# Will this change to a Trainium2 kernel pass its check?

The kernel runs 3 model parts in a row (w2v, aftf, olmo1) on the 8 cores of one Trainium2 chip. It is written with Tile and Bass and kept as a source tree under src/, which a build step joins into one file. The check builds it, runs it in the instruction-level simulator with the race detector on, and compares the outputs with a reference. The source before the change passes.

## The change

~~~diff
--- a/src/olmo1/down.py
+++ b/src/olmo1/down.py
@@ -12,10 +12,11 @@
         for r in range(4):
             nc.tensor.matmul(out, lhsT=sel[:, 96 - 32 * r : 224 - 32 * r], rhs=res[:, 4 * i + r, :], start=r == 0, stop=False)
         for j in range(8):
-            hid, dn, c = a[f"hid3_d{j // 2}"], a[f"dn{j // 2}"], 256 * (j % 2) + 128 * i
+            hid, c = a[f"hid3_d{j // 2}"], 256 * (j % 2) + 128 * i
             for r in range(8):
-                step = nc.tensor.matmul(out, lhsT=hid[:, r, c : c + 128], rhs=dn[:, r, j % 2, :], start=False, stop=j == 7 and r == 7)
-            s.last(s.pe, hid, dn)
+                dn = a[f"dn{j // 4}{r // 4}"]
+                step = nc.tensor.matmul(out, lhsT=hid[:, r, c : c + 128], rhs=dn[:, r % 4, j % 4, :], start=False, stop=j == 7 and r == 7)
+                s.last(s.pe, hid, dn)
         s.dve.wait(s.pe.tick(step))
         s.dve.tick(nc.vector.tensor_copy(y[:, :], out))
         s.last(s.pe, sel, res)
--- a/src/olmo1/gateup.py
+++ b/src/olmo1/gateup.py
@@ -3,13 +3,15 @@
 def quarter(K, q, loads=()):
     nc, a = K.nc, K.A
     z, hid = a["z3_d"], a[f"hid3_s{q}"]
-    names = (f"gate{q}", f"upw{q}")
+    half = q // 2
     with section(K, f"gateup{q}") as s:
         for j in range(2):
             ps, sg = a.pair[(2 * q + j) % 4], a[f"sg{j}"]
-            for i, w in enumerate(names):
+            for i, w in enumerate(("gate", "up")):
                 for c in range(16):
-                    lhsT = a[w][:, c // 8, c % 8, 128 * j : 128 * j + 128]
+                    piece = a[f"{w}{half}{c // 8}"]
+                    lhsT = piece[:, c % 8, :].rearrange("p (m j) -> p m j", j=4)[:, :, 2 * (q % 2) + j]
+                    s.last(s.pe, piece)
                     step = nc.tensor.matmul(ps[:, i, 0:256], lhsT=lhsT, rhs=z[:, :, 32 * c : 32 * c + 32], start=c == 0, stop=c == 15)
                 full = s.pe.tick(step)
                 if s.pe.n == 1:
@@ -20,6 +22,6 @@
             s.dve.wait(full, ready)
             done = s.dve.tick(nc.vector.tensor_tensor(out=hid[:, j, :], in0=sg[:, :], in1=ps[:, 1, 0:256], op=ALU.mult))
             s.free(done, a.pair[(2 * q + j) % 4], sg)
-        s.last(s.pe, z, *(a[w] for w in names))
+        s.last(s.pe, z)
         s.last(s.dve, hid)
 
--- a/src/olmo1/load.py
+++ b/src/olmo1/load.py
@@ -3,15 +3,19 @@
     nc.sync.dma_start(out=s[:, :].rearrange("p (h k) -> p h k", h=2), in_=K.ins["olmo1_g_m"][:].rearrange("(h p k) -> p h k", h=2, k=8))
 def cast(K):
     K.nc.gpsimd.tensor_copy(K.A["vec3"][:, :], K.A["vec3_b"][:, :])
-def gate_up(K, q):
-    c, loads = slice(256 * q, 256 * q + 256), []
-    for w, src in (("gate", "w_gate"), ("upw", "w_up")):
-        t = K.A[f"{w}{q}"]
-        for h in range(2):
-            rows = K.ins["olmo1_" + src][1024 * h : 1024 * h + 1024, c]
-            loads.append((t, t[:, h, :, :], rows.rearrange("(p k) n -> p k n", k=8)))
+def gate_up(K, *names):
+    loads = []
+    for n in names:
+        c, h, src = int(n[-2]), int(n[-1]), K.ins["olmo1_w_" + n[:-2]]
+        rows = src[1024 * h : 1024 * h + 1024, 512 * c : 512 * c + 512]
+        loads.append((K.A[n], K.A[n][:, :, :], rows.rearrange("(p k) n -> p k n", k=8)))
     return loads
-def down(K, q):
-    t, src = K.A[f"dn{q}"], K.ins["olmo1_w_down"][:, :].rearrange("(r j p) n -> p r j n", r=8, j=8)
-    return [(t, t[:, :, j, :], src[:, :, 2 * q + j, :]) for j in range(2)]
+def down(K, *names):
+    loads = []
+    for n in names:
+        c, r = int(n[-2]), int(n[-1])
+        rows = K.ins["olmo1_w_down"][:, :].rearrange("(r c p j) n -> p r c j n", r=8, c=2, j=4)[:, 4 * r : 4 * r + 4, c]
+        for i in range(4):
+            loads.append((K.A[n], K.A[n][:, i, :, :], rows[:, i]))
+    return loads
 
--- a/src/olmo1/plan.py
+++ b/src/olmo1/plan.py
@@ -1,22 +1,22 @@
 from src.common.types import BF16, F32
 KB = 1024
-GATE_AT = (0, 46, 86, 26)
-DOWN_AT = (70, 78, 181, 165)
+AT = {"gate00": 0, "gate01": 8, "up00": 46, "up01": 54, "gate10": 86, "gate11": 94, "up10": 16, "up11": 114}
+SINCE = {"gate10": 10, "gate11": 12, "up10": 11, "up11": 13}
+DOWN = {"dn00": (70, 13), "dn01": (78, 13), "dn10": (26, 15), "dn11": (165, 16)}
 PLAN = {
-    **{f"gate{i}": (GATE_AT[i] * KB, (128, 2, 8, 256), BF16, (2, 2, 12, 15)[i], (15, 16, 16, 16)[i]) for i in range(4)},
-    **{f"upw{i}": (GATE_AT[i] * KB + 8 * KB, (128, 2, 8, 256), BF16, (2, 2, 12, 15)[i], (15, 16, 16, 16)[i]) for i in range(4)},
-    **{f"dn{i}": (DOWN_AT[i] * KB, (128, 8, 2, 256), BF16, (13, 13, 14, 16)[i], 17) for i in range(4)},
+    **{n: (o * KB, (128, 8, 512), BF16, SINCE.get(n, 2), 15 if o < 16 else 16) for n, o in AT.items()},
+    **{n: (o * KB, (128, 4, 4, 256), BF16, since, 17) for n, (o, since) in DOWN.items()},
     "z3_s": (67 * KB, (128, 16, 32), BF16, 15, 16),
     "z3_d": (135 * KB, (128, 8, 512), BF16, 11, 16),
     "sel": (44 * KB, (32, 224), BF16, 14, 17),
     "sel_f": (45 * KB, (32, 224), F32, 14, 14),
-    "res3": (20 * KB, (32, 8, 256), BF16, 16, 17),
+    "y2c": (102 * KB, (32, 8, 256), BF16, 15, 16),
+    "res3": (122 * KB, (32, 8, 256), BF16, 15, 17),
     **{f"hid3_s{q}": ((62 + q) * KB, (128, 2, 256), BF16, 16, 17) for q in range(4)},
     **{f"hid3_d{q}": ((127, 156, 0, 8)[q] * KB, (128, 8, 512), BF16, 16, 17) for q in range(4)},
     "sg0": (193 * KB, (128, 256), F32, 16, 16),
     "sg1": (194 * KB, (128, 256), F32, 16, 16),
     **{f"y3_{i}": (66 * KB + 512 * i, (128, 256), BF16, 17, 17) for i in range(2)},
-    "y2c": (16 * KB, (32, 8, 256), BF16, 15, 17),
     "vec3": (197 * KB + 320, (128, 16), F32, 0, 15),
     "vec3_b": (197 * KB + 384, (128, 16), BF16, 0, 5),
 }
--- a/src/schedule.py
+++ b/src/schedule.py
@@ -52,7 +52,7 @@
         project.columns(K, A)
         gather(K, "hA_d", "hA_s")
         attend.steps(K, both, 4)
-        mlp.run(K, A, range(4), loads=olmo1_load.gate_up(K, 0) + olmo1_load.gate_up(K, 1))
+        mlp.run(K, A, range(4), loads=olmo1_load.gate_up(K, "gate00", "gate01", "up00", "up01"))
         mlp.run(K, A, downs=range(4))
         scatter(K, "pA_d0", "pA_s0")
         mlp.run(K, A, downs=range(4, 8))
@@ -85,7 +85,7 @@
         stores.send_stripes(K, a["y0_root"], w2v.A.stripes, a["yA"])
         mlp.run(K, B, downs=(0, 1, 2, 3))
     with exchange.round_of(K, 3, "p2_0_d0", "p2_0_d1", "z3_d"):
-        mlp.run(K, C, range(4), range(4), loads=olmo1_load.down(K, 0) + olmo1_load.down(K, 1))
+        mlp.run(K, C, range(4), range(4), loads=olmo1_load.gate_up(K, "gate10", "up10", "up11") + olmo1_load.down(K, "dn00", "dn01"))
         scatter(K, "p2_0_d0", "p2_0_s0")
         mlp.run(K, C, downs=range(4, 8))
         scatter(K, "p2_0_d1", "p2_0_s1")
@@ -98,12 +98,13 @@
         mlp.run(K, B, downs=(6, 7))
         mlp.run(K, D, downs=range(8))
         z3()
+        load_(K, "olmo1_late", olmo1_load.gate_up(K, "gate11") + olmo1_load.down(K, "dn10"))
     with exchange.round_of(K, 7, "hid3_d0", "hid3_d1", "pB_d0", "pB_d1", "p2_1_d0", "p2_1_d1", "res3"):
-        gateup.quarter(K, 0, olmo1_load.gate_up(K, 2) + olmo1_load.gate_up(K, 3))
+        gateup.quarter(K, 0)
         gather(K, "hid3_d0", "hid3_s0")
         scatter(K, "pB_d0", "pB_s0")
         scatter(K, "pB_d1", "pB_s1")
-        gateup.quarter(K, 1, olmo1_load.down(K, 2) + olmo1_load.down(K, 3))
+        gateup.quarter(K, 1, olmo1_load.down(K, "dn11"))
         gather(K, "hid3_d1", "hid3_s1")
         scatter(K, "p2_1_d0", "p2_1_s0")
         scatter(K, "p2_1_d1", "p2_1_s1")
~~~

## Review

The diff replaces the per-quarter gate, upw and dn tiles by pieces of the same size that are cut differently, moves loads between sections and adds a load_ named olmo1_late. This read of src/schedule.py is to find out in which order sections, loads and rounds stand.

~~~text
$ cat -n src/schedule.py | sed -n '1,80p'
1	from src.aftf import enter, mix, near
2	from src.aftf import groups as aftf_groups
3	from src.aftf import load as aftf_load
4	from src.aftf import plan as aftf_plan
5	from src.common import arena, consts, exchange, finish, mlp, project, stores, warm
6	from src.common.context import Kernel
7	from src.olmo1 import down, gateup
8	from src.olmo1 import enter as olmo1_enter
9	from src.olmo1 import load as olmo1_load
10	from src.olmo1 import plan as olmo1_plan
11	from src.w2v import attend, load, qkv
12	from src.w2v import enter as w2v_enter
13	from src.w2v import config as w2v
14	from src.w2v import plan as w2v_plan
15	from src.w2v.groups import GROUP
16	PLAN = {**consts.PLAN, **w2v_plan.PLAN, **aftf_plan.PLAN, **olmo1_plan.PLAN}
17	def run(tc, ins, outs):
18	    nc = tc.nc
19	    with nc.sbuf_tensor("arena", [128, arena.SIZE // 4], arena.F32) as slab:
20	        K = Kernel(tc, ins, outs, arena.Arena(nc, slab, PLAN))
21	        with tc.manual_schedule():
22	            stages(K)
23	def stages(K):
24	    a, load_ = K.A, K.stream.issue
25	    A, B, (C, D), P = GROUP["A"], GROUP["B"], aftf_groups.STRIPES, aftf_groups.PROJECT
26	    load_(K, "first", load.first(K))
27	    K.read_rank()
28	    load.norm_vectors(K)
29	    consts.make(K)
30	    load_(K, "heads", load.entered(K) + load.heads(K) + aftf_load.positions(K) + load.kept(K))
31	    load.other_vectors(K)
32	    with exchange.round_of(K, 6, "h0_1", "mixA_d", "mixB_d", "hA_d", "pA_d0", "pA_d1"):
33	        load.cast(K, 0, 16)
34	        w2v_enter.run(K)
35	        gather(K, "h0_1", "h0_s")
36	        load.biases(K)
37	        load.cast(K, 16, 39)
38	        near.weigh(K)
39	        qkv.run(K, 0)
40	        near.flip(K)
41	        load.residual(K)
42	        qkv.run(K, 1, load.second(K) + aftf_load.early(K))
43	        aftf_load.vectors(K)
44	        olmo1_load.vectors(K)
45	        aftf_load.biases(K)
46	        both = attend.Attend(K, (w2v.A, w2v.B))
47	        attend.steps(K, both, 12)
48	        scatter(K, "mixA_d", "mixA_s")
49	        attend.steps(K, both, 4)
50	        project.matmuls(K, A)
51	        project.norm(K, A)
52	        project.columns(K, A)
53	        gather(K, "hA_d", "hA_s")
54	        attend.steps(K, both, 4)
55	        mlp.run(K, A, range(4), loads=olmo1_load.gate_up(K, 0) + olmo1_load.gate_up(K, 1))
56	        mlp.run(K, A, downs=range(4))
57	        scatter(K, "pA_d0", "pA_s0")
58	        mlp.run(K, A, downs=range(4, 8))
59	        pA = scatter(K, "pA_d1", "pA_s1", later=True)
60	        attend.steps(K, both, 5)
61	        pA()
62	        scatter(K, "mixB_d", "mixB_s")
63	        aftf_load.cast(K)
64	        olmo1_load.cast(K)
65	    with exchange.round_of(K, 6, "x1_d", "hB_d", "mix2_d", "h2_d0", "h2_d1", "y0_root"):
66	        finish.run(K, A, ("stg2", 0))
67	        enter.run(K, a["yA"])
68	        project.matmuls(K, B)
69	        project.columns(K, aftf_groups.ENTER)
70	        x1 = gather(K, "x1_d", "x1_s", later=True)
71	        project.norm(K, B)
72	        project.columns(K, B)
73	        x1()
74	        gather(K, "hB_d", "hB_s")
75	        warm.run(K, 40)
76	        mix.run(K, aftf_load.late(K))
77	        scatter(K, "mix2_d", "mix2_s")
78	        mlp.run(K, B, range(3))
79	        project.matmuls(K, P)
80	        project.norm(K, P)
~~~

This read of the rest of src/schedule.py is to find out what surrounds z3, the new olmo1_late load and the two gateup quarters.

~~~text
$ cat -n src/schedule.py | sed -n '80,150p'
80	        project.norm(K, P)
81	        mlp.run(K, B, (3,))
82	        for p in (C, D):
83	            project.columns(K, p)
84	            gather(K, p.hd, p.h)
85	        stores.send_stripes(K, a["y0_root"], w2v.A.stripes, a["yA"])
86	        mlp.run(K, B, downs=(0, 1, 2, 3))
87	    with exchange.round_of(K, 3, "p2_0_d0", "p2_0_d1", "z3_d"):
88	        mlp.run(K, C, range(4), range(4), loads=olmo1_load.down(K, 0) + olmo1_load.down(K, 1))
89	        scatter(K, "p2_0_d0", "p2_0_s0")
90	        mlp.run(K, C, downs=range(4, 8))
91	        scatter(K, "p2_0_d1", "p2_0_s1")
92	        mlp.run(K, D, range(4))
93	        finish.run(K, C, ("stg2", 2))
94	        olmo1_enter.run(K, a["y2"])
95	        mlp.run(K, B, downs=(4, 5))
96	        olmo1_enter.columns(K)
97	        z3 = gather(K, "z3_d", "z3_s", later=True)
98	        mlp.run(K, B, downs=(6, 7))
99	        mlp.run(K, D, downs=range(8))
100	        z3()
101	    with exchange.round_of(K, 7, "hid3_d0", "hid3_d1", "pB_d0", "pB_d1", "p2_1_d0", "p2_1_d1", "res3"):
102	        gateup.quarter(K, 0, olmo1_load.gate_up(K, 2) + olmo1_load.gate_up(K, 3))
103	        gather(K, "hid3_d0", "hid3_s0")
104	        scatter(K, "pB_d0", "pB_s0")
105	        scatter(K, "pB_d1", "pB_s1")
106	        gateup.quarter(K, 1, olmo1_load.down(K, 2) + olmo1_load.down(K, 3))
107	        gather(K, "hid3_d1", "hid3_s1")
108	        scatter(K, "p2_1_d0", "p2_1_s0")
109	        scatter(K, "p2_1_d1", "p2_1_s1")
110	        scatter(K, "res3", "y2c")
111	        down.selector(K)
112	    with exchange.round_of(K, 6, "hid3_d2", "hid3_d3", "y0_root", "y1_root", "y2_root0", "y2_root1"):
113	        for q in (2, 3):
114	            gateup.quarter(K, q)
115	            gather(K, f"hid3_d{q}", f"hid3_s{q}")
116	        finish.run(K, B)
117	        finish.run(K, D)
118	        stores.send_stripes(K, a["y0_root"], w2v.B.stripes, a["yB"])
119	        stores.send_stripes(K, a["y1_root"], ((0, 1), (256, 1)), a["y2"])
120	        stores.store(K, 0, a["y0_root"])
121	        stores.store(K, 1, a["y1_root"])
122	        for i in range(2):
123	            down.run(K, i)
124	            stores.send_columns(K, a[f"y2_root{i}"], a[f"y3_{i}"])
125	    for i in range(2):
126	        stores.store(K, 2, a[f"y2_root{i}"], 128 * i)
127	def gather(K, dst, src, later=False):
128	    return exchange.gather(K, K.A[dst][:, :, :], K.A[src][:, :, :], later)
129	def scatter(K, dst, src, later=False):
130	    return exchange.scatter(K, K.A[dst][:, :, :], K.A[src][:, :, :], later)
~~~

This listing is to find out which files src holds, so that the plan, section and load code can be located.

~~~text
$ wc -l src/*
    1 src/NAME
    3 src/aftf/config.py
   14 src/aftf/enter.py
   10 src/aftf/groups.py
   24 src/aftf/load.py
   57 src/aftf/mix.py
   31 src/aftf/near.py
   37 src/aftf/plan.py
  206 src/build.py
   28 src/common/arena.py
   17 src/common/consts.py
   22 src/common/context.py
   40 src/common/exchange.py
   20 src/common/finish.py
   58 src/common/mlp.py
   17 src/common/norms.py
   49 src/common/project.py
   40 src/common/section.py
   11 src/common/stores.py
   26 src/common/stream.py
    5 src/common/types.py
    8 src/common/warm.py
    6 src/main.py
    2 src/olmo1/config.py
   22 src/olmo1/down.py
   35 src/olmo1/enter.py
   24 src/olmo1/gateup.py
   16 src/olmo1/load.py
   22 src/olmo1/plan.py
  130 src/schedule.py
    8 src/shards.py
  101 src/w2v/attend.py
   22 src/w2v/config.py
   69 src/w2v/enter.py
   10 src/w2v/groups.py
   41 src/w2v/load.py
   53 src/w2v/plan.py
   48 src/w2v/qkv.py
 1333 total
~~~

The lines showed that z3() closes round 3 at line 100, that gateup quarters 0 and 1 follow, and that src/common holds arena.py, section.py, stream.py and exchange.py. This read is to find out how the arena places tiles and checks overlap.

~~~text
$ cat -n src/common/arena.py | sed -n '1,28p'
1	from src.common.types import BF16, F32
2	SIZE = 207 * 1024
3	PAIRS = 4
4	def width(shape, dtype):
5	    n = 4 if dtype == F32 else 2
6	    for d in shape[1:]:
7	        n *= d
8	    return n
9	def check(plan):
10	    rows = [(o, o + width(s, t), a, b, n) for n, (o, s, t, a, b) in plan.items()]
11	    for i, (lo, hi, a, b, n) in enumerate(rows):
12	        assert hi <= SIZE and lo % 32 == 0, f"{n} ends at {hi}"
13	        for lo2, hi2, a2, b2, n2 in rows[:i]:
14	            assert hi <= lo2 or hi2 <= lo or b < a2 or b2 < a, f"{n} and {n2} share bytes in stages {max(a, a2)}..{min(b, b2)}"
15	class Arena:
16	    def __init__(self, nc, slab, plan):
17	        check(plan)
18	        base = nc.lookup_mloc(slab).addr
19	        self.t = {n: nc.alloc_sbuf_tensor_at(n, list(s), t, offset=base + o) for n, (o, s, t, _, _) in plan.items()}
20	        for name, shape in (("y0_root", [1280, 1024]), ("y1_root", [512, 1024]), ("y2_root0", [128, 2048]), ("y2_root1", [128, 2048])):
21	            self.t[name] = nc.dram_tensor(name, shape, BF16)
22	        self.pair = [nc.alloc_psum_tensor(f"pair{i}", [128, 2, 512], F32) for i in range(PAIRS)]
23	    def __getitem__(self, name):
24	        return self.t[name]
25	    def bank(self, i):
26	        return self.pair[i // 2][:, i % 2, :]
27	    def half(self, i):
28	        return self.pair[i // 2][:, i % 2, :].bitcast(BF16)
~~~

The arena lines showed that check() asserts when two tiles share bytes in overlapping stages, and that each tile of the plan is placed at the slab's base plus its plan offset. This read is to find out how a section tracks reads, last users and frees of a tile.

~~~text
$ cat -n src/common/section.py | sed -n '1,40p'
1	from contextlib import contextmanager
2	ENGINES = ("tensor", "scalar", "vector", "gpsimd")
3	def whole(t):
4	    return t[tuple(slice(None) for _ in t.shape)]
5	class Clock:
6	    def __init__(self, section, engine, sem):
7	        self.section, self.engine, self.sem, self.n, self.seen = section, engine, sem, 0, {}
8	    def tick(self, step):
9	        step.then_inc(self.sem, 1)
10	        self.n += 1
11	        return self, self.n
12	    def wait(self, *marks):
13	        for clock, n in marks:
14	            if clock.section is self.section and self.seen.get(clock, 0) < n:
15	                self.seen[clock] = n
16	                self.engine.wait_ge(clock.sem, n)
17	class Section:
18	    def __init__(self, nc, sems, done):
19	        self.done, self.at_end, self.loads = done, {}, {}
20	        self.sp = Clock(self, nc.sync, None)
21	        self.clocks = [Clock(self, getattr(nc, e), sem) for e, sem in zip(ENGINES, sems)]
22	        self.pe, self.act, self.dve, self.pool = self.clocks
23	    def free(self, mark, *tensors):
24	        self.done.setdefault((mark[0].sem, mark[1]), []).extend(map(whole, tensors))
25	    def last(self, clock, *tensors):
26	        for t in tensors:
27	            self.at_end[clock, t.name] = t
28	    def close(self):
29	        for (clock, _), t in self.at_end.items():
30	            self.free((clock, clock.n), t)
31	        for c in self.clocks:
32	            if c.n:
33	                self.done.setdefault((c.sem, c.n), [])
34	@contextmanager
35	def section(K, name):
36	    done = {}
37	    with K.nc.named_scope(name), K.tc.tile_critical(name=name, done=done):
38	        s = Section(K.nc, K.sems, done)
39	        yield s
40	        s.close()
~~~

The arena lines showed plan stages guarded by one assertion, nothing on semaphores. This read of src/common/stream.py is to find out what a load waits for.

~~~text
$ cat -n src/common/stream.py | sed -n '1,26p'
1	from src.common.section import section, whole
2	RING = 8
3	class Stream:
4	    def __init__(self, tc):
5	        self.ring = [tc.alloc_semaphore(f"load{i}") for i in range(RING)]
6	        self.turn = 0
7	    def put(self, K, s, loads, *marks):
8	        s.sp.wait(*marks)
9	        for tensor, dst, src in loads:
10	            sem = self.ring[self.turn % RING]
11	            n = s.loads.get(sem.num, 0)
12	            if self.turn >= RING:
13	                K.nc.sync.wait_ge(sem, n)
14	            s.loads[sem.num] = n + 16
15	            K.nc.sync.dma_start(out=dst, in_=src).then_inc(sem, 16)
16	            s.done.setdefault((sem, n + 16), []).append(whole(tensor))
17	            self.turn += 1
18	    def issue(self, K, name, loads):
19	        with section(K, "load_" + name) as s:
20	            self.put(K, s, loads)
21	def folded(K, name, src, k=8):
22	    t = K.A[name]
23	    return t, whole(t), K.ins[src][:, :].rearrange("(p k) n -> p k n", k=k)
24	def blocked(K, name, src):
25	    t = K.A[name]
26	    return t, whole(t), K.ins[src][:, :].rearrange("(k p) n -> p k n", p=128)
~~~

The stream lines showed a ring of eight semaphores, counts kept per section, and a wait on the sync engine before each reuse. This read of src/common/mlp.py is to find out where the loads argument is put and after which marks.

~~~text
$ cat -n src/common/mlp.py | sed -n '1,58p'
1	from src.common.section import section
2	from src.common.types import ACTF
3	def chunks(T):
4	    n = 8 if 8 * T <= 512 else 4
5	    return [(r, n) for r in range(0, 8, n)]
6	class Banks:
7	    def __init__(self, K, s):
8	        self.K, self.s, self.i, self.emptied = K, s, 0, []
9	    def take(self, n):
10	        self.s.pe.wait(*self.emptied[-2:-1] if self.i > 1 else ())
11	        self.i += 1
12	        return self.K.A.bank(6 + (self.i - 1) % 2)[:, 0:n]
13	    def give(self, mark):
14	        self.emptied.append(mark)
15	        return mark
16	def up(K, s, p, banks, tiles):
17	    nc, a, T = K.nc, K.A, p.T
18	    h, w, hid = a[p.hd], a[p.wup], a[p.hid]
19	    for j in tiles:
20	        for r0, nr in chunks(T):
21	            ps = banks.take(nr * T)
22	            for k in range(8):
23	                cols = h[:, r0 : r0 + nr, T * k : T * k + T]
24	                mm = nc.tensor.matmul(ps, lhsT=w[:, k, 128 * j : 128 * j + 128], rhs=cols, start=k == 0, stop=k == 7)
25	            s.act.wait(s.pe.tick(mm))
26	            b, out = a[p.vec][:, p.bup + j : p.bup + j + 1], hid[:, j, r0 * T : r0 * T + nr * T]
27	            s.last(s.pe, h, w)
28	            s.last(s.act, hid, a[p.vec], a.pair[3])
29	            banks.give(s.act.tick(nc.scalar.activation(out=out, in_=ps, func=ACTF.Gelu_apprx_tanh, bias=b)))
30	            yield
31	def down(K, s, p, banks, tiles):
32	    nc, a, T = K.nc, K.A, p.T
33	    w, hid = a[p.wdn], a[p.hid]
34	    s.pe.wait(*banks.emptied[-1:])
35	    for j in tiles:
36	        for r0, nr in chunks(T):
37	            ps = banks.take(nr * T)
38	            for k in range(4):
39	                mm = nc.tensor.matmul(ps, lhsT=w[:, k, 128 * j : 128 * j + 128], rhs=hid[:, k, r0 * T : r0 * T + nr * T], start=k == 0, stop=k == 3)
40	            e, copy = ((s.dve, nc.vector.tensor_copy), (s.act, nc.scalar.copy))[banks.i % 2]
41	            e.wait(s.pe.tick(mm))
42	            out = a[f"{p.ps}{j // 4}"]
43	            s.last(s.pe, w, hid)
44	            s.last(e, out, a.pair[3])
45	            banks.give(e.tick(copy(out[:, r0 : r0 + nr, T * (j % 4) : T * (j % 4) + T], ps.rearrange("p (s t) -> p s t", t=T))))
46	            yield
47	def run(K, p, ups=(), downs=(), beside=None, loads=()):
48	    a = K.A
49	    with section(K, f"mlp_{p.hid}_{len(ups)}{len(downs)}") as s:
50	        banks = Banks(K, s)
51	        if beside:
52	            beside.into(s, (4,))
53	        for other, steps in ((None, up(K, s, p, banks, ups)), (beside, down(K, s, p, banks, downs))):
54	            for _ in steps:
55	                if banks.i == 1:
56	                    K.stream.put(K, s, loads, (s.pe, 1))
57	                if other:
58	                    other.step()
~~~

The arena's check compares byte ranges and declared stages. This read of src/aftf/plan.py is to find out which tiles lie near the new offsets 16, 86, 94, 102, 114, 122, 26 and 165 KB and in which stages.

~~~text
$ cat -n src/aftf/plan.py | sed -n '1,37p'
1	from src.common.types import BF16, F32
2	KB = 1024
3	PLAN = {
4	    "pos": (42 * KB, (128, 4, 512), BF16, 0, 9),
5	    "nearT": (156 * KB + 256, (128, 1280), BF16, 0, 10),
6	    "wq2": (22 * KB, (128, 8, 128), BF16, 0, 10),
7	    "wk2": (24 * KB, (128, 8, 128), BF16, 0, 10),
8	    "wv2": (20 * KB, (128, 8, 128), BF16, 0, 10),
9	    "wup2": (26 * KB, (128, 8, 512), BF16, 0, 14),
10	    "wdn2": (34 * KB, (128, 4, 1024), BF16, 0, 14),
11	    "wo2": (70 * KB, (128, 8, 1024), BF16, 8, 12),
12	    "x1_s": (123 * KB + 512, (128, 8, 64), BF16, 8, 10),
13	    "x1_d": (135 * KB, (128, 8, 512), BF16, 7, 10),
14	    "heT": (62 * KB, (128, 512), BF16, 10, 10),
15	    "hvT": (63 * KB, (128, 512), BF16, 10, 10),
16	    "sig": (64 * KB, (128, 512), BF16, 10, 10),
17	    "heN": (65 * KB, (128, 4, 128), BF16, 10, 10),
18	    "hvN": (66 * KB, (128, 4, 128), BF16, 10, 10),
19	    "rden": (114 * KB, (128, 512), F32, 10, 10),
20	    "mix2_s": (119 * KB, (128, 8, 64), BF16, 10, 12),
21	    "mix2_d": (120 * KB, (128, 8, 64), BF16, 10, 12),
22	    "xC": (110 * KB, (64, 1024), F32, 8, 15),
23	    "zg2": (205 * KB, (64, 1024), BF16, 8, 15),
24	    **{f"h2_s{h}": (124 * KB + 512 + 512 * h, (128, 8, 32), BF16, 12, 14) for h in range(2)},
25	    **{f"h2_d{h}": ((127 + 4 * h) * KB, (128, 8, 256), BF16, 10, 14) for h in range(2)},
26	    **{f"hid2_{h}": ((155 + 2 * h) * KB, (128, 4, 256), BF16, 14, 14) for h in range(2)},
27	    **{f"p2_{h}_s{j}": ((165 + 8 * h + 2 * j) * KB, (128, 8, 128), BF16, 14, 15) for h in range(2) for j in range(2)},
28	    **{f"p2_{h}_d{j}": ((169 + 8 * h + 2 * j) * KB, (128, 8, 128), BF16, 10, 15) for h in range(2) for j in range(2)},
29	    "y2": (42 * KB, (64, 1024), BF16, 15, 17),
30	    "bo2": (199 * KB, (64, 1024), BF16, 5, 8),
31	    "bd2": (201 * KB, (64, 1024), BF16, 5, 15),
32	    "vec2": (197 * KB + 160, (128, 40), F32, 0, 15),
33	    "vec2_b": (198 * KB, (128, 40), BF16, 0, 7),
34	    "stg2": (197 * KB + 512, (128, 3, 16), F32, 4, 15),
35	    "negmax": (198 * KB + 512, (128, 8), F32, 0, 10),
36	    "bkrow": (198 * KB + 128, (1, 128), BF16, 0, 10),
37	}
~~~

This read of src/w2v/plan.py is to find out which tiles lie near the new offsets and in which stages.

~~~text
$ cat -n src/w2v/plan.py | sed -n '1,53p'
1	from src.common.types import BF16, F32
2	KB = 1024
3	PLAN = {
4	    **{f"xt{t}": ((46 + 2 * t) * KB, (128, 1024), BF16, 0, 0) for t in range(5)},
5	    "xe1": (56 * KB, (80, 1024), BF16, 0, 0),
6	    "h0_s": (58 * KB, (128, 8, 80), BF16, 0, 1),
7	    "h0_0": (0, (128, 8, 640), BF16, 0, 1),
8	    "h0_1": (10 * KB, (128, 8, 640), BF16, 0, 1),
9	    "wq1": (121 * KB, (128, 8, 128), BF16, 0, 1),
10	    "wk1": (123 * KB, (128, 8, 128), BF16, 0, 1),
11	    "wv1": (125 * KB, (128, 8, 128), BF16, 0, 1),
12	    "vT": (190 * KB, (128, 640), BF16, 1, 1),
13	    "qA": (135 * KB, (128, 512), BF16, 1, 6),
14	    "qB": (136 * KB, (128, 768), BF16, 1, 6),
15	    "kT": (137 * KB + 512, (128, 1280), BF16, 1, 6),
16	    "v": (140 * KB, (128, 10, 128), BF16, 1, 6),
17	    "p0": (142 * KB + 512, (128, 640), BF16, 2, 6),
18	    "p1": (142 * KB + 1792, (128, 640), BF16, 2, 6),
19	    "p2": (142 * KB + 3072, (128, 640), BF16, 2, 6),
20	    "p3": (142 * KB + 4352, (128, 640), BF16, 2, 6),
21	    **{f"pT{i}": ((181 * KB, 147 * KB + 512)[i // 2] + 4480 * (i % 2), (128, 5, 448), BF16, 2, 6) for i in range(4)},
22	    "wo1": (70 * KB, (128, 8, 1024), BF16, 0, 7),
23	    "wup1": (86 * KB, (128, 8, 512), BF16, 0, 9),
24	    "wdn1": (94 * KB, (128, 4, 1024), BF16, 0, 11),
25	    "xA": (102 * KB, (64, 1024), F32, 0, 8),
26	    "xB": (106 * KB, (96, 1024), F32, 0, 13),
27	    "xAb": (110 * KB, (64, 1024), BF16, 0, 1),
28	    "xBb": (112 * KB, (96, 1024), BF16, 0, 1),
29	    "mixA_s": (114 * KB, (128, 8, 64), BF16, 2, 4),
30	    "mixA_d": (115 * KB, (128, 8, 64), BF16, 0, 4),
31	    "mixB_s": (116 * KB, (128, 8, 96), BF16, 3, 7),
32	    "mixB_d": (117 * KB + 512, (128, 8, 96), BF16, 0, 7),
33	    "hA_s": (121 * KB, (128, 8, 64), BF16, 4, 6),
34	    "hB_s": (122 * KB, (128, 8, 96), BF16, 7, 9),
35	    "hA_d": (127 * KB, (128, 8, 512), BF16, 0, 6),
36	    "hB_d": (143 * KB, (128, 8, 768), BF16, 7, 9),
37	    "hidA": (159 * KB, (128, 4, 512), BF16, 6, 6),
38	    "hidB": (159 * KB, (128, 4, 768), BF16, 9, 11),
39	    **{f"pA_s{h}": (165 * KB + 4096 * h, (128, 8, 256), BF16, 6, 8) for h in range(2)},
40	    **{f"pA_d{h}": (173 * KB + 4096 * h, (128, 8, 256), BF16, 0, 8) for h in range(2)},
41	    **{f"pB_s{h}": (181 * KB + 6144 * h, (128, 8, 384), BF16, 11, 13) for h in range(2)},
42	    **{f"pB_d{h}": (143 * KB + 6144 * h, (128, 8, 384), BF16, 11, 13) for h in range(2)},
43	    "yA": (193 * KB, (64, 1024), BF16, 8, 10),
44	    "yB": (195 * KB, (96, 1024), BF16, 13, 14),
45	    "vec1_b": (199 * KB, (128, 40), BF16, 0, 1),
46	    "vec1": (197 * KB, (128, 40), F32, 0, 13),
47	    "bo1": (66 * KB, (96, 1024), BF16, 0, 1),
48	    "bd1": (68 * KB, (96, 1024), BF16, 0, 13),
49	    "st1": (62 * KB + 512, (128, 6, 16), F32, 0, 1),
50	    "stg1": (197 * KB + 768, (128, 2, 16), F32, 4, 13),
51	    "att1": (63 * KB, (128, 20, 4), F32, 2, 6),
52	    "zg": (64 * KB, (96, 1024), BF16, 4, 7),
53	}
~~~

Stages in the plan do not follow program order, since pB_d ends at 13 yet is used at schedule line 104. The section lines showed that a section is one tile_critical block with a done map of semaphore counts to tensors, and the mlp lines that loads are put after the first tensor-engine tick of the section. This grep is to find which docs lines describe critical sections and done maps.

~~~text
$ grep -rnE 'tile_critical|block_collective|shared_outs|alloc_sbuf_tensor_at|overlap' docs
(library or docs, not printed)
~~~

The plan lines gave offsets but not the users of each tile. This grep is to find the source lines that use y2c, res3, z3_s, xB, xC, mix2_s, x1_s and h2_s tiles by name.

~~~text
$ grep -rnE 'y2c|res3|z3_s|"(xA|xB|xC)"|mix2_|x1_s|h2_s|hB_s|wup2|wup1|wdn1|wo2|w[qkv]2|rden' src
src/olmo1/down.py:10:    sel, res, y, out = a["sel"], a["res3"], a[f"y3_{i}"], a.bank(4 + 2 * i)[:, 0:256]
src/olmo1/plan.py:9:    "z3_s": (67 * KB, (128, 16, 32), BF16, 15, 16),
src/olmo1/plan.py:13:    "res3": (20 * KB, (32, 8, 256), BF16, 16, 17),
src/olmo1/plan.py:19:    "y2c": (16 * KB, (32, 8, 256), BF16, 15, 17),
src/olmo1/enter.py:16:    z, z3, vec = a["zg2"], a["z3_s"], a["vec3"]
src/olmo1/enter.py:32:            step = nc.vector.tensor_copy(a["y2c"][:, 4 * h : 4 * h + 4, :].rearrange("p s n -> p (s n)"), a["y2"][0:32, :])
src/olmo1/enter.py:35:        s.last(s.dve, a["y2"], a["y2c"])
src/schedule.py:65:    with exchange.round_of(K, 6, "x1_d", "hB_d", "mix2_d", "h2_d0", "h2_d1", "y0_root"):
src/schedule.py:70:        x1 = gather(K, "x1_d", "x1_s", later=True)
src/schedule.py:74:        gather(K, "hB_d", "hB_s")
src/schedule.py:77:        scatter(K, "mix2_d", "mix2_s")
src/schedule.py:97:        z3 = gather(K, "z3_d", "z3_s", later=True)
src/schedule.py:101:    with exchange.round_of(K, 7, "hid3_d0", "hid3_d1", "pB_d0", "pB_d1", "p2_1_d0", "p2_1_d1", "res3"):
src/schedule.py:110:        scatter(K, "res3", "y2c")
src/aftf/mix.py:30:    heT, hvT, sig, heN, hvN, rden = (a[n] for n in ("heT", "hvT", "sig", "heN", "hvN", "rden"))
src/aftf/mix.py:32:        k, full = project(K, s, 0, "wk2", a["bkrow"][:, :])
src/aftf/mix.py:38:        v, full = project(K, s, 1, "wv2")
src/aftf/mix.py:42:        q, full = project(K, s, 2, "wq2")
src/aftf/mix.py:47:        s.dve.wait(s.dve.tick(nc.vector.reciprocal(rden[:, :], a.bank(4))), gate)
src/aftf/mix.py:48:        part = s.dve.tick(nc.vector.tensor_tensor(out=rden[:, :], in0=rden[:, :], in1=sig[:, :], op=ALU.mult))
src/aftf/mix.py:50:        dst = a["mix2_s"][:, :, :].rearrange("p s (h i) -> p h s i", h=2)
src/aftf/mix.py:53:            step = nc.vector.tensor_tensor(out=dst[:, h], in0=two(rden), in1=two(a.bank(5)), op=ALU.mult)
src/aftf/mix.py:55:        s.last(s.pe, a["x1_d"], a["wk2"], a["wv2"], a["wq2"], a["bkrow"], a["ones"], a["ident"], a["nearT"])
src/aftf/mix.py:56:        s.last(s.dve, heT, hvT, sig, heN, hvN, rden, a["mix2_s"], vec, m, *a.pair[0:3])
src/aftf/groups.py:3:ENTER = SimpleNamespace(T=MINE, at=0, z="zg2", h="x1_s", vec="vec2", gain=GA, bias=BA, banks=(4, 5))
src/aftf/groups.py:4:PROJECT = SimpleNamespace(T=MINE, mix="mix2_d", w="wo2", x="xC", z="zg2", scratch="stg2", row=1, eps=EPS, after="bd2")
src/aftf/groups.py:7:        T=32, at=32 * h, z="zg2", h=f"h2_s{h}", vec="vec2", gain=GM, bias=BM, banks=((4, 5), (0, 2))[h], hd=f"h2_d{h}", wup="wup2", hid=f"hid2_{h}", bup=BUP,
src/aftf/groups.py:8:        wdn="wdn2", ps=f"p2_{h}_s", pd=f"p2_{h}_d", x="xC", y="y2",
src/aftf/plan.py:6:    "wq2": (22 * KB, (128, 8, 128), BF16, 0, 10),
src/aftf/plan.py:7:    "wk2": (24 * KB, (128, 8, 128), BF16, 0, 10),
src/aftf/plan.py:8:    "wv2": (20 * KB, (128, 8, 128), BF16, 0, 10),
src/aftf/plan.py:9:    "wup2": (26 * KB, (128, 8, 512), BF16, 0, 14),
src/aftf/plan.py:11:    "wo2": (70 * KB, (128, 8, 1024), BF16, 8, 12),
src/aftf/plan.py:12:    "x1_s": (123 * KB + 512, (128, 8, 64), BF16, 8, 10),
src/aftf/plan.py:19:    "rden": (114 * KB, (128, 512), F32, 10, 10),
src/aftf/plan.py:20:    "mix2_s": (119 * KB, (128, 8, 64), BF16, 10, 12),
src/aftf/plan.py:21:    "mix2_d": (120 * KB, (128, 8, 64), BF16, 10, 12),
src/aftf/plan.py:22:    "xC": (110 * KB, (64, 1024), F32, 8, 15),
src/aftf/plan.py:24:    **{f"h2_s{h}": (124 * KB + 512 + 512 * h, (128, 8, 32), BF16, 12, 14) for h in range(2)},
src/aftf/enter.py:12:        s.pool.tick(nc.gpsimd.tensor_tensor(out=a["xC"][:, :], in0=x[:, :], in1=a["bo2"][:, :], op=ALU.add))
(50 lines in all)
~~~

The docs grep pointed to docs/trainium-docs/programming-models/02-tile.md lines 86 to 160 for the rules. This read is to find out what a critical section with a done map waits for.

~~~text
$ cat -n docs/trainium-docs/programming-models/02-tile.md | sed -n '80,159p'
(library or docs, not printed)
~~~

By 02-tile.md line 154, Tile orders accesses to tensors that alloc_sbuf_tensor_at put on shared bytes under different names, outside section bodies and at their edges; by line 157, the body's own wait_ge on a semaphore listed in done= gets the count at entry added. Shared bytes follow from plan.py offsets and schedule order, ring counts from stream.py lines 10 to 17, column order from load.py, gateup.py and down.py. Still open: simulator acceptance of the strided lhsT. What does the check return?

## Verdict

1. The change splits gate, up and down weights into 8 KB pieces, permutes hidden columns and moves loads, y2c and res3.
2. Order: a piece holds columns 512c+4m+j. The quarter takes j=2(q%2)+j', and for rank r and column block j of down.py, dn takes row 1024r+512c+4p+j%4 with c=j//4, from piece r//4 at index r%4. Both sides agree.
3. Bytes: gate10 at 86 KB follows wup1, last used at schedule line 81; up10 at 16 follows wv2 and wq2 (mix, line 76); up11 at 114 follows rden and mix2_d (line 79) and ends at 122, where res3 begins. gate11 at 94 follows wdn1 (line 98), and dn10 at 26 follows wup2 (line 92). Tile orders accesses to such tiles, placed by alloc_sbuf_tensor_at under different names, outside section bodies and at their edges (02-tile.md line 154).
4. Counts: line 88 now puts 3+8=11 loads on 8 ring semaphores; stream.py line 13 waits before each reuse, and the values listed in done= count from the section's entry (02-tile.md line 147).
5. Queue: the late load stands after the sections that read wdn1 and wup2; no later work is awaited in the lines read.
6. The heaviest risk is overwriting a live tile, because plan stages are not program order; B's late tiles xB, pB_s and pB_d lie outside the moved bytes. Strided lhsT stays open. Likely outcome: it passes.

Forecast: passes.

## The check

~~~text
tile_stack_w2v_aftf_olmo1.py: 36 modules, 1172 lines
Relative error of output 0 in the simulator: 3.564e-03
Relative error of output 1 in the simulator: 4.761e-03
Relative error of output 2 in the simulator: 5.763e-03
1 passed
~~~

## What the pass rests on

The check answered the open question: it passed, so the strided lhsT is accepted. Worst relative error printed is 5.763e-03, for output 2. Safety likely rests most on the late load standing after the last read of wdn1, whose bytes gate11 takes at 94 KB. What does the check report when that load stands ahead of the B downs 6 and 7?

The place of olmo1_late after the B downs 6 and 7 keeps gate11, at 94 KB to 102 KB, from overwriting wdn1 on the same bytes while mlp.py down still has to read it at line 39. The plan assertion sees stages 11 and 12 and cannot notice the order. With the load ahead, Tile should order the alias accesses as traced, so the tensor engine should read gate11 bytes through wdn1: a bad read rather than a race.

~~~diff
--- a/src/schedule.py
+++ b/src/schedule.py
@@ -95,10 +95,10 @@
         mlp.run(K, B, downs=(4, 5))
         olmo1_enter.columns(K)
         z3 = gather(K, "z3_d", "z3_s", later=True)
+        load_(K, "olmo1_late", olmo1_load.gate_up(K, "gate11") + olmo1_load.down(K, "dn10"))
         mlp.run(K, B, downs=(6, 7))
         mlp.run(K, D, downs=range(8))
         z3()
-        load_(K, "olmo1_late", olmo1_load.gate_up(K, "gate11") + olmo1_load.down(K, "dn10"))
     with exchange.round_of(K, 7, "hid3_d0", "hid3_d1", "pB_d0", "pB_d1", "p2_1_d0", "p2_1_d1", "res3"):
         gateup.quarter(K, 0)
         gather(K, "hid3_d0", "hid3_s0")
~~~

The build should accept the kernel. The simulator should stop at the matmul of mlp.py line 39 in the B downs 6 and 7 with a read of wdn1 potentially conflicting with gate11, and no race or deadlock should be named.

~~~text
tile_stack_w2v_aftf_olmo1.py: 36 modules, 1172 lines
E   concourse.bass_interp.WorkerFailure: Worker process crashed during simulation: 1 (exit code 1), 2 (exit code 1), 3 (exit code 1), 4 (exit code 1), 5 (exit code 1), 6 (exit code 1), 7 (exit code 1), 8 (exit code 1)
E   Worker 1 raised RuntimeError: Attempt to read data for sbuf tensor timed_kernel/wdn1_126 (id: 39) accessed memory that's potentially conflicting with
E     - timed_kernel/gate11_206 (debug: Some(OpDebugInfo(OpDebugInfoData { op_name: None, tensorizer_id: None, filename: Some("tile_stack_w2v_aftf_olmo1.py"), lineno: Some(396), bass_funcname: Some("common_arena__Arena.__init__"), kernel_name: Some("test_tile_stack_w2v_aftf_olmo1:timed_kernel"), 
E    [len(self.mem_ids) = 145]
E   caused by RuntimeError: in instruction I-2564: OpDebugInfo(OpDebugInfoData { op_name: None, tensorizer_id: None, filename: Some("tile_stack_w2v_aftf_olmo1.py"), lineno: Some(525), bass_funcname: Some("common_mlp__down"), kernel_name: Some("test_tile_stack_w2v_aftf_olmo1:timed_kernel/mlp_hidB_02"), 
E   (The other workers' errors are in this exception's `raised`, and on stderr.)
1 failed
~~~

## Why

In src/schedule.py the changed kernel traces the olmo1_late load of gate11 after mlp.run(K, B, downs=(6, 7)). src/w2v/plan.py puts wdn1 at 94 KB, on the 8 KB that gate11 takes, and down in src/common/mlp.py reads the weights at line 39. With the whole load, dn10 included, moved ahead of those downs, the D downs and z3(), the build went through, and the printed error, worker 1's, is a read of wdn1 in mlp_hidB_02 potentially conflicting with gate11. The plan's stages were the same in both runs. The runs do not isolate the other moved tiles, the ring semaphores or the strided lhsT.

In these runs, the kernel passed with the load onto wdn1's bytes (upw2 before the change, gate11 after) traced behind B's last downs, and failed with gate11's traced ahead.

Read before the verdict: src/schedule.py:1-80, src/schedule.py:80-150, src/common/arena.py:1-28, src/common/section.py:1-40, src/common/stream.py:1-26, src/common/mlp.py:1-58, src/aftf/plan.py:1-37, src/w2v/plan.py:1-53, docs/trainium-docs/programming-models/02-tile.md:80-159.
